# Will this change to a Trainium2 kernel pass its check?

The kernel runs 3 model parts in a row (vith, minicpm2, bitnet) on the 8 cores of one Trainium2 chip. It is written with Tile and Bass and kept as a source tree under src/, which a build step joins into one file. The check builds it, runs it in the instruction-level simulator with the race detector on, and compares the outputs with a reference. The source before the change passes.

## The change

~~~diff
--- a/src/common/rows.py
+++ b/src/common/rows.py
@@ -1,15 +1,18 @@
 from src.common.section import wait
 def turn(k, out, y, banks):
     nc, tiles, n = k.nc, y.shape[1], y.shape[2]
+    free = {}
     for i, (b, lo) in enumerate(zip(banks, range(0, tiles, 8))):
         w = min(8, tiles - lo)
+        if b in free:
+            wait(nc.tensor, *free[b])
         ps = k.bank16(b, n, w * 128)
         for t in range(w):
             tr = nc.tensor.transpose(ps[:, t * 128 : (t + 1) * 128], y[:, lo + t, :], k.sb["ident"][:])
         v = k.pe.mark(tr)
         name, line, engine, copy = ("act", k.act, nc.scalar, nc.scalar.copy) if i % 2 == 0 else ("dve", k.dve, nc.vector, nc.vector.tensor_copy)
         wait(engine, k.pe, v)
-        line.mark(copy(out[:, lo * 128 : (lo + w) * 128], ps))
+        free[b] = line, line.mark(copy(out[:, lo * 128 : (lo + w) * 128], ps))
         k.finish(pe=["ident", b, *k.named(y)], **{name: [b, *k.named(out)]})
         yield
 
--- a/src/common/stream.py
+++ b/src/common/stream.py
@@ -1,5 +1,5 @@
 from src.common.section import section
-RING = 4
+RING = 6
 class Load:
     def __init__(self, name, src, stage, view=lambda t: t[:], cut=1):
         self.name, self.src, self.stage, self.view, self.cut = name, src, stage, view, cut
@@ -36,11 +36,13 @@
         for _ in range(count):
             with section(self.k, f"load_{self.issued}"):
                 self._issue()
-    def beside(self, count):
+    def beside(self, count, each=1):
         k = self.k
-        for _ in range(count):
+        while count > 0:
             if k.pe.count:
                 k.nc.sync.wait_ge(k.pe.sem, k.pe.count)
-            self._issue()
+            for _ in range(min(each, count)):
+                self._issue()
+            count -= each
             yield
 
--- a/src/schedule.py
+++ b/src/schedule.py
@@ -26,26 +26,26 @@
     weave(k, "warm_start", warm(k, 3, 1, 8))
 def _vith(k, stream):
     k.stage = "v_qkv"
-    weave(k, "v_qkv0", v_qkv.run(k, V0), (stream.beside(6), 0, 1))
-    weave(k, "v_qkv1", v_qkv.run(k, V1), (stream.beside(6), 0, 1))
+    weave(k, "v_qkv0", v_qkv.run(k, V0), (stream.beside(8, 2), 0, 1))
+    weave(k, "v_qkv1", v_qkv.run(k, V1), (stream.beside(9, 2), 0, 1))
     weave(k, "m_tables", m_tables.turn(k))
     weave(k, "b_tables", b_tables.build(k))
     k.stage = "v_attn"
-    weave(k, "v_attn0", v_attention.run(k, V0), (stream.beside(6), 0, 1), (warm(k, 0, 6, 3), 0, 1))
+    weave(k, "v_attn0", v_attention.run(k, V0), (stream.beside(10, 2), 0, 1), (warm(k, 0, 6, 3), 0, 1))
     weave(k, "v_oproj0", v_oproj.run(k, V0))
     v_oproj.share(k, V0)
-    weave(k, "v_attn1", v_attention.run(k, V1), (stream.beside(2), 0, 1), (warm(k, 0, 6, 3), 0, 1))
+    weave(k, "v_attn1", v_attention.run(k, V1), (stream.beside(8, 2), 0, 1), (warm(k, 0, 6, 3), 0, 1))
     weave(k, "v_norm0", v_norms.second(k, V0), (v_oproj.run(k, V1, banks=(0, 1, 3, 4)), 0, 1))
     v_norms.share(k, V0)
     v_oproj.share(k, V1)
     weave(k, "b_keys", b_cache.turns(k, [(lo, min(60, lo + 8), 3 + i % 5, i % 2 == 0) for i, lo in enumerate(range(0, 60, 8))]), (m_mlp.clear(k), 4, 1))
     k.stage = "v_mlp"
-    weave(k, "v_up0", v_mlp.up(k, V0, banks=(0, 1, 3, 4, 5), lag=4), (v_norms.second(k, V1), 1, 1), (stream.beside(6), 0, 1))
+    weave(k, "v_up0", v_mlp.up(k, V0, banks=(0, 1, 3, 4, 5), lag=4), (v_norms.second(k, V1), 1, 1))
     v_norms.share(k, V1)
-    weave(k, "v_down0", v_mlp.down(k, V0), (stream.beside(3), 0, 1))
+    weave(k, "v_down0", v_mlp.down(k, V0))
     v_oproj.share(k, V0)
-    weave(k, "v_up1", v_mlp.up(k, V1), (stream.beside(4), 0, 1))
-    weave(k, "v_down1", v_mlp.down(k, V1, every=5), (_v0_to_m(k), 0, 1), (stream.beside(2), 0, 1))
+    weave(k, "v_up1", v_mlp.up(k, V1))
+    weave(k, "v_down1", v_mlp.down(k, V1, every=5), (_v0_to_m(k), 2, 1))
     m_norms.share(k, A)
     m_norms.share(k, B)
     v_oproj.share(k, V1)
@@ -59,26 +59,26 @@
 def _minicpm2(k, stream):
     k.stage = "m_ab"
     weave(k, "m_qkva", warm(k, 3, 1, 8), (m_qkv.run(k, A), 0, 1), (m_norms.keep_input(k, A), 0, 1))
-    weave(k, "m_attna", m_attention.run(k, A), (m_qkv.run(k, B), 0, 1), (stream.beside(5), 0, 1))
+    weave(k, "m_attna", m_attention.run(k, A), (m_qkv.run(k, B), 0, 1), (stream.beside(8, 2), 0, 1), (v_output.turn(k, V0, (2, 2)), 0, 1))
+    v_output.store(k, V0)
     weave(k, "m_oproja", m_oproj.run(k, A))
     m_oproj.share(k, A)
-    weave(k, "m_firstc", _v1_to_m(k), (stream.beside(2), 0, 1), (m_norms.keep_input(k, B), 3, 1))
+    weave(k, "m_firstc", _v1_to_m(k), (m_norms.keep_input(k, B), 3, 1))
     m_norms.share(k, C)
     weave(k, "m_attnb0", m_attention.run(k, B, (0,)), (warm(k, 0, 4, 2), 0, 1))
     weave(k, "m_norm2a", m_norms.second(k, A), (m_norms.keep_input(k, C), 2, 1))
     m_norms.share(k, A)
-    weave(k, "m_attnb1", m_attention.run(k, B, (1,)), (v_output.turn(k, V0, (1, 2)), 0, 1), (warm(k, 0, 4, 3), 0, 1))
-    v_output.store(k, V0)
-    weave(k, "m_gatea", m_mlp.gate_up(k, A, every=12, lag=1), (m_attention.run(k, B, (2,)), 0, 1), (stream.beside(6), 0, 1))
+    weave(k, "m_attnb1", m_attention.run(k, B, (1,)), (v_output.turn(k, V1, (1, 2)), 0, 1), (warm(k, 0, 4, 3), 0, 1))
+    v_output.store(k, V1)
+    weave(k, "m_gatea", m_mlp.gate_up(k, A, every=12, lag=1), (m_attention.run(k, B, (2,)), 0, 1), (stream.beside(5), 0, 1))
     weave(k, "m_downa", m_mlp.down(k, A))
     m_oproj.share(k, A)
     weave(k, "m_oprojb", m_oproj.run(k, B, banks=(0, 1, 3, 4)))
     m_oproj.share(k, B)
-    weave(k, "m_qkvc", m_qkv.run(k, C), (v_output.turn(k, V1, (6, 7)), 0, 1))
+    weave(k, "m_qkvc", m_qkv.run(k, C))
     k.stage = "m_c"
     weave(k, "b_first", _a_to_bitnet(k))
     b_norms.share(k)
-    v_output.store(k, V1)
     weave(k, "m_attnc0", m_attention.run(k, C, (0,)), (m_output.turn(k, A, (1, 2)), 0, 1), (warm(k, 0, 4, 3), 0, 1))
 def _a_to_bitnet(k):
     yield from m_output.finish(k, A)
@@ -110,19 +110,19 @@
     b_norms.share(k)
     m_oproj.share(k, B)
     weave(k, "m_gatec0", m_mlp.gate_up(k, C, 0, 2, every=12), (stream.beside(4), 0, 1))
-    weave(k, "b_gate", b_mlp.gate(k), (stream.beside(4), 0, 1))
-    weave(k, "b_up", b_mlp.up(k), (m_output.finish(k, B), 1, 1))
+    weave(k, "m_finb", m_output.finish(k, B))
+    weave(k, "b_gate", b_mlp.gate(k), (m_output.turn(k, B, (6, 7)), 1, 1), (stream.beside(4), 0, 1))
+    m_output.store(k, B)
+    weave(k, "b_up", b_mlp.up(k))
     b_mlp.share(k)
     v_output.to_dram(k)
-    m_output.to_dram(k, A)
+    m_output.to_dram(k, A, B)
     k.stage = "tail"
-    weave(k, "m_gatec1", m_mlp.gate_up(k, C, 2, 4, every=12), (m_output.turn(k, B, (6, 7)), 0, 1))
+    weave(k, "m_gatec1", m_mlp.gate_up(k, C, 2, 4, every=12))
     weave(k, "b_down", b_down.run(k))
     b_down.store(k)
     weave(k, "m_downc", m_mlp.down(k, C, banks=(0, 1, 3, 4)))
     m_oproj.share(k, C)
-    m_output.store(k, B)
-    m_output.to_dram(k, B)
     weave(k, "m_finc", m_output.finish(k, C))
     weave(k, "m_rowsc", m_output.turn(k, C, (6, 7)))
     m_output.store_last(k, C)
--- a/src/vith/plan.py
+++ b/src/vith/plan.py
@@ -38,7 +38,7 @@
         (f"v_part{_n}", (128, CORES, TILES * _w), BF16, "v_attn", "v_mlp" if _p is V0 else "m_ab"),
         (f"v_rs{_n}", (128, CORES, TILES * _w), BF16, "start", "v_mlp" if _p is V0 else "m_ab"),
         (f"v_hid{_n}", (128, HID_TILES, _p.count), BF16, "v_mlp", "v_mlp"),
-        (f"v_y{_n}", (128, TILES, _w), BF16, "v_mlp", "m_ab" if _p is V0 else "m_c"),
+        (f"v_y{_n}", (128, TILES, _w), BF16, "v_mlp", "m_ab"),
     ]
 def _rows(name, p=128):
     return lambda k: k.ins[name][:, :].rearrange("(t p) m -> p t m", p=p)
~~~

## Review

The diff rewrites the bank handling of turn in src/common/rows.py, adding a free map and a wait on nc.tensor before a bank is reused. This look reads the whole file: what does turn mark, wait on and finish?

~~~text
$ cat -n src/common/rows.py | sed -n '1,60p'
1	from src.common.section import wait
2	def turn(k, out, y, banks):
3	    nc, tiles, n = k.nc, y.shape[1], y.shape[2]
4	    for i, (b, lo) in enumerate(zip(banks, range(0, tiles, 8))):
5	        w = min(8, tiles - lo)
6	        ps = k.bank16(b, n, w * 128)
7	        for t in range(w):
8	            tr = nc.tensor.transpose(ps[:, t * 128 : (t + 1) * 128], y[:, lo + t, :], k.sb["ident"][:])
9	        v = k.pe.mark(tr)
10	        name, line, engine, copy = ("act", k.act, nc.scalar, nc.scalar.copy) if i % 2 == 0 else ("dve", k.dve, nc.vector, nc.vector.tensor_copy)
11	        wait(engine, k.pe, v)
12	        line.mark(copy(out[:, lo * 128 : (lo + w) * 128], ps))
13	        k.finish(pe=["ident", b, *k.named(y)], **{name: [b, *k.named(out)]})
14	        yield
~~~

The file is 14 lines: turn writes a bank on nc.tensor, copies it on scalar or vector by the parity of i, and calls k.finish with named tiles. The diff hands banks (2, 2) to v_output.turn beside m_attna. This look reads the schedule: which weaves surround each moved v_output.turn call?

~~~text
$ cat -n src/schedule.py | sed -n '1,80p'
1	from src.bitnet import cache as b_cache, down as b_down, mix as b_mix, mlp as b_mlp, norms as b_norms, oproj as b_oproj, qkv as b_qkv, rope as b_rope, scores as b_scores, tables as b_tables
2	from src.common import consts, vectors
3	from src.common.matmul import warm
4	from src.common.parts import A, B, C, V0, V1
5	from src.common.section import weave
6	from src.minicpm2 import attention as m_attention, mlp as m_mlp, norms as m_norms, oproj as m_oproj, output as m_output, qkv as m_qkv, tables as m_tables
7	from src.vith import attention as v_attention, embed, mlp as v_mlp, norms as v_norms, oproj as v_oproj, output as v_output, qkv as v_qkv
8	STAGES = ["start", "v_qkv", "v_attn", "v_mlp", "m_ab", "m_c", "b_attn", "b_oproj", "b_mlp", "tail", "end"]
9	def _start(k, stream):
10	    embed.load(k)
11	    embed.load_vectors(k)
12	    weave(k, "vectors_clear", vectors.clear(k))
13	    consts.build(k)
14	    stream.now(3)
15	    vectors.load(k)
16	    weave(k, "embed", embed.turn(k))
17	    for half in (V0, V1):
18	        weave(k, f"v_first{half.name}", v_norms.first(k, half))
19	        v_norms.share(k, half)
20	    m_tables.load(k, k.nc.sync)
21	    b_tables.load(k, k.nc.sync)
22	    m_tables.build(k)
23	    weave(k, "vectors", vectors.turn(k, 3))
24	    for half in (V0, V1):
25	        weave(k, f"v_bias{half.name}", v_norms.add_bias(k, half, "vith_b_o"))
26	    weave(k, "warm_start", warm(k, 3, 1, 8))
27	def _vith(k, stream):
28	    k.stage = "v_qkv"
29	    weave(k, "v_qkv0", v_qkv.run(k, V0), (stream.beside(6), 0, 1))
30	    weave(k, "v_qkv1", v_qkv.run(k, V1), (stream.beside(6), 0, 1))
31	    weave(k, "m_tables", m_tables.turn(k))
32	    weave(k, "b_tables", b_tables.build(k))
33	    k.stage = "v_attn"
34	    weave(k, "v_attn0", v_attention.run(k, V0), (stream.beside(6), 0, 1), (warm(k, 0, 6, 3), 0, 1))
35	    weave(k, "v_oproj0", v_oproj.run(k, V0))
36	    v_oproj.share(k, V0)
37	    weave(k, "v_attn1", v_attention.run(k, V1), (stream.beside(2), 0, 1), (warm(k, 0, 6, 3), 0, 1))
38	    weave(k, "v_norm0", v_norms.second(k, V0), (v_oproj.run(k, V1, banks=(0, 1, 3, 4)), 0, 1))
39	    v_norms.share(k, V0)
40	    v_oproj.share(k, V1)
41	    weave(k, "b_keys", b_cache.turns(k, [(lo, min(60, lo + 8), 3 + i % 5, i % 2 == 0) for i, lo in enumerate(range(0, 60, 8))]), (m_mlp.clear(k), 4, 1))
42	    k.stage = "v_mlp"
43	    weave(k, "v_up0", v_mlp.up(k, V0, banks=(0, 1, 3, 4, 5), lag=4), (v_norms.second(k, V1), 1, 1), (stream.beside(6), 0, 1))
44	    v_norms.share(k, V1)
45	    weave(k, "v_down0", v_mlp.down(k, V0), (stream.beside(3), 0, 1))
46	    v_oproj.share(k, V0)
47	    weave(k, "v_up1", v_mlp.up(k, V1), (stream.beside(4), 0, 1))
48	    weave(k, "v_down1", v_mlp.down(k, V1, every=5), (_v0_to_m(k), 0, 1), (stream.beside(2), 0, 1))
49	    m_norms.share(k, A)
50	    m_norms.share(k, B)
51	    v_oproj.share(k, V1)
52	def _v0_to_m(k):
53	    yield from v_output.finish(k, V0)
54	    for part in (A, B):
55	        yield from m_norms.first(k, part, k.dve.count)
56	def _v1_to_m(k):
57	    yield from v_output.finish(k, V1)
58	    yield from m_norms.first(k, C, k.dve.count)
59	def _minicpm2(k, stream):
60	    k.stage = "m_ab"
61	    weave(k, "m_qkva", warm(k, 3, 1, 8), (m_qkv.run(k, A), 0, 1), (m_norms.keep_input(k, A), 0, 1))
62	    weave(k, "m_attna", m_attention.run(k, A), (m_qkv.run(k, B), 0, 1), (stream.beside(5), 0, 1))
63	    weave(k, "m_oproja", m_oproj.run(k, A))
64	    m_oproj.share(k, A)
65	    weave(k, "m_firstc", _v1_to_m(k), (stream.beside(2), 0, 1), (m_norms.keep_input(k, B), 3, 1))
66	    m_norms.share(k, C)
67	    weave(k, "m_attnb0", m_attention.run(k, B, (0,)), (warm(k, 0, 4, 2), 0, 1))
68	    weave(k, "m_norm2a", m_norms.second(k, A), (m_norms.keep_input(k, C), 2, 1))
69	    m_norms.share(k, A)
70	    weave(k, "m_attnb1", m_attention.run(k, B, (1,)), (v_output.turn(k, V0, (1, 2)), 0, 1), (warm(k, 0, 4, 3), 0, 1))
71	    v_output.store(k, V0)
72	    weave(k, "m_gatea", m_mlp.gate_up(k, A, every=12, lag=1), (m_attention.run(k, B, (2,)), 0, 1), (stream.beside(6), 0, 1))
73	    weave(k, "m_downa", m_mlp.down(k, A))
74	    m_oproj.share(k, A)
75	    weave(k, "m_oprojb", m_oproj.run(k, B, banks=(0, 1, 3, 4)))
76	    m_oproj.share(k, B)
77	    weave(k, "m_qkvc", m_qkv.run(k, C), (v_output.turn(k, V1, (6, 7)), 0, 1))
78	    k.stage = "m_c"
79	    weave(k, "b_first", _a_to_bitnet(k))
80	    b_norms.share(k)
~~~

The diff moves v_output and m_output calls and shortens the life of v_y in src/vith/plan.py. This look lists the lines of src/ that name the tiles v_y, m_row and the functions of the output modules: where are these functions called, and which tiles do they name?

~~~text
$ grep -rnE 'v_y|v_row|v_out|m_row|m_out|def (turn|store|to_dram|store_last|finish|bank16|named|mark|wait|weave)\b' src
src/main.py:10:RECEIVERS = ("v_hall", "v_rs", "m_hall", "m_rs", "b_hall", "b_mine", "b_xs", "b_hidall", "b_outall", "m_rowsall")
src/main.py:17:    k.dram = {"v_out": nc.dram_tensor("v_out", [512, 1280], BF16, addr_space="Shared"), "m_out": nc.dram_tensor("m_out", [512, 1536], BF16, addr_space="Shared")}
src/minicpm2/output.py:4:    return k.sb[{"a": "m_rowsa", "b": "rows0", "c": "rows1"}[part.name]][0 : part.width, :]
src/minicpm2/output.py:5:def finish(k, part):
src/minicpm2/output.py:8:def turn(k, part, banks):
src/minicpm2/output.py:10:def store(k, part):
src/minicpm2/output.py:11:    exchange.rows_everywhere(k, k.dram["m_out"][:, :], _rows(k, part), (part,))
src/minicpm2/output.py:12:def to_dram(k, *parts):
src/minicpm2/output.py:14:    k.nc.sync.dma_start(k.outs[1][rows, :], k.dram["m_out"][rows, :], cond=k.is_rank0)
src/minicpm2/output.py:15:def store_last(k, part):
src/minicpm2/output.py:16:    exchange.gather(k, k.sb["m_rowsall"][:], _rows(k, part))
src/minicpm2/output.py:17:    k.nc.sync.dma_start(k.outs[1][part.cols, :].rearrange("(r n) f -> n r f", n=part.width), k.sb["m_rowsall"][:])
src/minicpm2/tables.py:17:def turn(k):
src/minicpm2/plan.py:32:    ("m_rowsall", (32, CORES, WIDTH), BF16, "tail", "end"),
src/minicpm2/plan.py:33:    ("m_rowsa", (12, WIDTH), BF16, "m_c", "end"),
src/minicpm2/norms.py:7:    return k.sb[f"v_y{half.name}"][:, :, slots]
src/schedule.py:6:from src.minicpm2 import attention as m_attention, mlp as m_mlp, norms as m_norms, oproj as m_oproj, output as m_output, qkv as m_qkv, tables as m_tables
src/schedule.py:7:from src.vith import attention as v_attention, embed, mlp as v_mlp, norms as v_norms, oproj as v_oproj, output as v_output, qkv as v_qkv
src/schedule.py:53:    yield from v_output.finish(k, V0)
src/schedule.py:57:    yield from v_output.finish(k, V1)
src/schedule.py:70:    weave(k, "m_attnb1", m_attention.run(k, B, (1,)), (v_output.turn(k, V0, (1, 2)), 0, 1), (warm(k, 0, 4, 3), 0, 1))
src/schedule.py:71:    v_output.store(k, V0)
src/schedule.py:77:    weave(k, "m_qkvc", m_qkv.run(k, C), (v_output.turn(k, V1, (6, 7)), 0, 1))
src/schedule.py:81:    v_output.store(k, V1)
src/schedule.py:82:    weave(k, "m_attnc0", m_attention.run(k, C, (0,)), (m_output.turn(k, A, (1, 2)), 0, 1), (warm(k, 0, 4, 3), 0, 1))
src/schedule.py:84:    yield from m_output.finish(k, A)
src/schedule.py:92:    m_output.store(k, A)
src/schedule.py:114:    weave(k, "b_up", b_mlp.up(k), (m_output.finish(k, B), 1, 1))
src/schedule.py:116:    v_output.to_dram(k)
src/schedule.py:117:    m_output.to_dram(k, A)
src/schedule.py:119:    weave(k, "m_gatec1", m_mlp.gate_up(k, C, 2, 4, every=12), (m_output.turn(k, B, (6, 7)), 0, 1))
src/schedule.py:124:    m_output.store(k, B)
src/schedule.py:125:    m_output.to_dram(k, B)
src/schedule.py:126:    weave(k, "m_finc", m_output.finish(k, C))
src/schedule.py:127:    weave(k, "m_rowsc", m_output.turn(k, C, (6, 7)))
src/schedule.py:128:    m_output.store_last(k, C)
src/common/norm.py:66:    row, ps = k.sb[f"nm_row_{tag}"][:, 0:n], k.bank(STAT_BANK, 128, n, col0=256)
src/common/norm.py:78:    k.finish(pe=[STAT_BANK, "ones", f"nm_sq_{tag}"], act=[STAT_BANK, "eps", f"nm_row_{tag}"], dve=[f"nm_row_{tag}", f"nm_xg_{tag}", *k.named(out, *([bias] if bias is not None else []))])
src/common/section.py:6:    def mark(self, inst):
src/common/section.py:10:def wait(engine, line, count):
(65 lines in all)
~~~

The schedule.py lines printed by the listing and the grep showed each old position of the moved calls, and minicpm2/output.py line 4 showed that m_output's part B uses rows0 and part C rows1. The diff moves v_output.turn and m_output.turn in time, so this look asks: which tiles does v_output.turn write, and what do its finish, store and to_dram use?

~~~text
$ cat -n src/vith/output.py | sed -n '1,30p'
1	from src.common import exchange, norm, residual, rows
2	from src.common.parts import A, B, C, V0
3	from src.vith.config import WIDTH
4	def _rows(k, part):
5	    return k.sb[f"rows{part.name}"][:, 0:WIDTH]
6	def finish(k, part):
7	    n = part.name
8	    yield from residual.add(k, k.sb[f"v_x{n}"][:], k.sb[f"v_rs{n}"][:], norm.BANK, copy16=k.sb[f"v_y{n}"][:], keep=False)
9	def turn(k, part, banks):
10	    yield from rows.turn(k, _rows(k, part), k.sb[f"v_y{part.name}"][:], banks)
11	def store(k, part):
12	    exchange.rows_everywhere(k, k.dram["v_out"][:, :], _rows(k, part), (A, B) if part is V0 else (C,))
13	def to_dram(k):
14	    k.nc.sync.dma_start(k.outs[0][:, :], k.dram["v_out"][:, :], cond=k.is_rank0)
~~~

minicpm2/output.py line 4 named rows0 and rows1 for parts B and C, and the stream RING rises from 4 to 6 in the diff. This look asks: where are rows0, rows1, the ring slots and the banks used or sized in src/?

~~~text
$ grep -rnE 'rows[01]|rows\{|RING|ring|\.beside|\.now\(|stream\.|def rows_everywhere|STAT_BANK =|bank16\(' src
src/minicpm2/output.py:4:    return k.sb[{"a": "m_rowsa", "b": "rows0", "c": "rows1"}[part.name]][0 : part.width, :]
src/minicpm2/tables.py:24:        ps = k.bank16(c, 128, 512)
src/minicpm2/plan.py:34:    ("rows0", (32, WIDTH), BF16, "m_ab", "end"),
src/minicpm2/plan.py:35:    ("rows1", (32, WIDTH), BF16, "m_ab", "end"),
src/minicpm2/qkv.py:31:    ps = k.bank16(bank, rows, len(tiles) * DIM)
src/schedule.py:14:    stream.now(3)
src/schedule.py:29:    weave(k, "v_qkv0", v_qkv.run(k, V0), (stream.beside(6), 0, 1))
src/schedule.py:30:    weave(k, "v_qkv1", v_qkv.run(k, V1), (stream.beside(6), 0, 1))
src/schedule.py:34:    weave(k, "v_attn0", v_attention.run(k, V0), (stream.beside(6), 0, 1), (warm(k, 0, 6, 3), 0, 1))
src/schedule.py:37:    weave(k, "v_attn1", v_attention.run(k, V1), (stream.beside(2), 0, 1), (warm(k, 0, 6, 3), 0, 1))
src/schedule.py:43:    weave(k, "v_up0", v_mlp.up(k, V0, banks=(0, 1, 3, 4, 5), lag=4), (v_norms.second(k, V1), 1, 1), (stream.beside(6), 0, 1))
src/schedule.py:45:    weave(k, "v_down0", v_mlp.down(k, V0), (stream.beside(3), 0, 1))
src/schedule.py:47:    weave(k, "v_up1", v_mlp.up(k, V1), (stream.beside(4), 0, 1))
src/schedule.py:48:    weave(k, "v_down1", v_mlp.down(k, V1, every=5), (_v0_to_m(k), 0, 1), (stream.beside(2), 0, 1))
src/schedule.py:62:    weave(k, "m_attna", m_attention.run(k, A), (m_qkv.run(k, B), 0, 1), (stream.beside(5), 0, 1))
src/schedule.py:65:    weave(k, "m_firstc", _v1_to_m(k), (stream.beside(2), 0, 1), (m_norms.keep_input(k, B), 3, 1))
src/schedule.py:72:    weave(k, "m_gatea", m_mlp.gate_up(k, A, every=12, lag=1), (m_attention.run(k, B, (2,)), 0, 1), (stream.beside(6), 0, 1))
src/schedule.py:91:    weave(k, "m_attnc1", m_attention.run(k, C, (1,)), (stream.beside(5), 0, 1), (warm(k, 0, 4, 2), 0, 1))
src/schedule.py:100:    weave(k, "m_oprojc", m_oproj.run(k, C, banks=(0, 1, 3, 4)), (stream.beside(4), 0, 1))
src/schedule.py:102:    weave(k, "m_gateb1", m_mlp.gate_up(k, B, 2, 4, every=12), (stream.beside(4), 0, 1))
src/schedule.py:107:    weave(k, "m_downb", m_mlp.down(k, B, banks=(0, 1, 3, 4)), (stream.beside(2), 0, 1))
src/schedule.py:112:    weave(k, "m_gatec0", m_mlp.gate_up(k, C, 0, 2, every=12), (stream.beside(4), 0, 1))
src/schedule.py:113:    weave(k, "b_gate", b_mlp.gate(k), (stream.beside(4), 0, 1))
src/common/norm.py:3:BANK, STAT_BANK = 2, 7
src/common/stream.py:2:RING = 4
src/common/stream.py:20:        self.ring = [k.tc.alloc_semaphore(f"load{i}") for i in range(RING)]
src/common/stream.py:26:        slot = self.issued % RING
src/common/stream.py:27:        sem, before = self.ring[slot], self.counts.get(slot, 0)
src/common/rows.py:6:        ps = k.bank16(b, n, w * 128)
src/common/vectors.py:30:    ps = k.bank16(bank, 128, TOTAL)
src/common/attention.py:4:RING = 3
src/common/attention.py:10:def run(k, units, p_ring, stat, mixes, by_act):
src/common/attention.py:27:        if u - RING in turned:
src/common/attention.py:28:            wait(act, k.pe, turned[u - RING])
src/common/attention.py:29:        p = p_ring[0 : unit.rows, u % RING, 0 : unit.keys]
src/common/attention.py:33:        p = p_ring[0 : unit.rows, u % RING, :]
src/common/attention.py:40:        ps = k.bank16(T_BANKS[u % 2], 128, len(unit.starts) * unit.rows)
src/common/attention.py:46:        src = k.bank16(T_BANKS[u % 2], 128, len(unit.starts) * unit.rows).rearrange("p (c n) -> p c n", n=unit.rows)
src/common/exchange.py:18:def rows_everywhere(k, out, rows, parts):
src/common/kernel.py:11:    def bank16(self, i, rows, cols, row0=0, col0=0):
(50 lines in all)
~~~

The grep named src/common/section.py lines 6 and 10 as mark and wait, the calls that the new lines of turn use. This look asks: what do mark, wait, weave and section do, and how does a wait by count order two engines?

~~~text
$ cat -n src/common/section.py | sed -n '1,70p'
1	from contextlib import contextmanager
2	SETS = 3
3	class Line:
4	    def __init__(self, tc, name):
5	        self.sem, self.count = tc.alloc_semaphore(name), 0
6	    def mark(self, inst):
7	        inst.then_inc(self.sem, 1)
8	        self.count += 1
9	        return self.count
10	def wait(engine, line, count):
11	    if count:
12	        engine.wait_ge(line.sem, count)
13	class Lines:
14	    def __init__(self, tc):
15	        self.sets = [{n: Line(tc, f"{n}{i}") for n in ("pe", "act", "dve", "pool")} for i in range(SETS)]
16	        self.turn = 0
17	    def next(self):
18	        self.turn += 1
19	        lines = self.sets[self.turn % SETS]
20	        for line in lines.values():
21	            line.count = 0
22	        return lines
23	@contextmanager
24	def section(k, name):
25	    lines = k.lines.next()
26	    k.pe, k.act, k.dve, k.pool = (lines[n] for n in ("pe", "act", "dve", "pool"))
27	    k.done = {}
28	    with k.tc.tile_critical(name=name, done=k.done):
29	        yield
30	        for line in lines.values():
31	            if line.count:
32	                k.done.setdefault((line.sem, line.count), [])
33	def weave(k, name, main, *others):
34	    with section(k, name):
35	        for i, _ in enumerate(main):
36	            for stage, first, every in others:
37	                if i >= first and (i - first) % every == 0:
38	                    next(stage, None)
39	        for stage, _, _ in others:
40	            for _ in stage:
41	                pass
~~~

Lines 3 to 41 of section.py showed that a wait is a greater-or-equal test on one counter, and that weave drains each side generator. vith/output.py lines 5 to 10 showed that v_y and rows are used. The diff changes the depth of the load stream, so this look asks: what does the stream's issue wait on?

~~~text
$ cat -n src/common/stream.py | sed -n '1,50p'
1	from src.common.section import section
2	RING = 4
3	class Load:
4	    def __init__(self, name, src, stage, view=lambda t: t[:], cut=1):
5	        self.name, self.src, self.stage, self.view, self.cut = name, src, stage, view, cut
6	    def pieces(self):
7	        return [(self, i) for i in range(self.cut)]
8	    def operands(self, k, i):
9	        dst, src = self.view(k.sb[self.name]), self.src(k)
10	        if self.cut == 1:
11	            return dst, src
12	        n = dst.shape[1]
13	        lo, hi = i * n // self.cut, (i + 1) * n // self.cut
14	        return dst[:, lo:hi], src[:, lo:hi]
15	class Stream:
16	    def __init__(self, k, loads, stages):
17	        self.k, self.stages = k, stages
18	        self.queue = [piece for load in loads for piece in load.pieces()]
19	        self.issued, self.counts = 0, {}
20	        self.ring = [k.tc.alloc_semaphore(f"load{i}") for i in range(RING)]
21	    def _issue(self):
22	        k, (load, i) = self.k, self.queue.pop(0)
23	        assert self.stages.index(load.stage) <= self.stages.index(k.stage), f"{load.name} is not due in {k.stage}"
24	        if self.counts.get("section") is not k.done:
25	            self.counts = {"section": k.done}
26	        slot = self.issued % RING
27	        sem, before = self.ring[slot], self.counts.get(slot, 0)
28	        if before:
29	            k.nc.sync.wait_ge(sem, before)
30	        dst, src = load.operands(k, i)
31	        k.nc.sync.dma_start(dst, src).then_inc(sem, 16)
32	        self.counts[slot] = before + 16
33	        k.done.setdefault((sem, before + 16), []).append(k.sb[load.name][:])
34	        self.issued += 1
35	    def now(self, count):
36	        for _ in range(count):
37	            with section(self.k, f"load_{self.issued}"):
38	                self._issue()
39	    def beside(self, count):
40	        k = self.k
41	        for _ in range(count):
42	            if k.pe.count:
43	                k.nc.sync.wait_ge(k.pe.sem, k.pe.count)
44	            self._issue()
45	            yield
~~~

section.py set the weave order; the diff puts v_output.turn on bank 2 beside m_attna and m_output.turn on banks 6 and 7 beside b_gate. This look asks: which PSUM banks do the attention, qkv, gate and down code name, and which loads with which stage are built with Load?

~~~text
$ grep -rnE 'BANKS? *=|BANKS,|banks=|bank = |\.bank\(|T_BANKS|Load\(|def _?(gate|up|run|share)\(' src
src/minicpm2/mlp.py:6:BANKS = (0, 1)
src/minicpm2/mlp.py:34:    yield from pipeline(k, groups, BANKS, take, every, lag)
src/minicpm2/mlp.py:35:    k.finish(pe=[*BANKS, "m_wgate", "m_wup", f"m_hall{n}"], act=[*BANKS, "m_gate"], dve=[*BANKS, "m_gate", f"m_hid{n}"])
src/minicpm2/mlp.py:41:def down(k, part, every=None, banks=BANKS):
src/minicpm2/plan.py:63:    Load("m_wqkv", _tiles("minicpm2_w_q", cols=slice(0, 128)), "v_qkv", _part(0, 128)),
src/minicpm2/plan.py:64:    Load("m_wqkv", _tiles("minicpm2_w_k"), "v_qkv", _part(128, 192)),
src/minicpm2/plan.py:65:    Load("m_wqkv", _tiles("minicpm2_w_q", cols=slice(128, 192)), "v_qkv", _part(192, 256)),
src/minicpm2/plan.py:66:    Load("m_wqkv", _tiles("minicpm2_w_v"), "v_qkv", _part(256, 320)),
src/minicpm2/plan.py:67:    Load("m_wo01", lambda k: k.ins["minicpm2_w_o"][0:128, :], "v_attn"),
src/minicpm2/plan.py:68:    Load("m_wo2", lambda k: k.ins["minicpm2_w_o"][128:192, :], "v_attn", lambda t: t[0:64, :]),
src/minicpm2/plan.py:69:    Load("m_wgate", _tiles("minicpm2_w_gate"), "v_attn", cut=4),
src/minicpm2/plan.py:70:    Load("m_wup", _tiles("minicpm2_w_up"), "v_attn", cut=4),
src/minicpm2/plan.py:71:    Load("m_wdown", lambda k: k.ins["minicpm2_w_down"][0:384, :].rearrange("(t p) m -> p t m", p=128), "v_attn", lambda t: t[:, 0:3, :], cut=3),
src/minicpm2/plan.py:72:    Load("m_wdown", lambda k: k.ins["minicpm2_w_down"][384:480, :], "v_attn", lambda t: t[32:128, 3, :]),
src/minicpm2/attention.py:19:        ps = k.bank(bank, DIM, part.count, row0=row)
src/minicpm2/attention.py:27:def run(k, part, heads=range(HEADS)):
src/minicpm2/qkv.py:7:    ps = k.bank(bank, rows, part.count)
src/minicpm2/qkv.py:20:    ps = k.bank(bank, 128, n)
src/minicpm2/qkv.py:37:def run(k, part):
src/minicpm2/qkv.py:55:    ps = k.bank(1, 128, part.count)
src/minicpm2/norms.py:8:def share(k, part):
src/minicpm2/oproj.py:3:BANKS = (0, 1)
src/minicpm2/oproj.py:4:def run(k, part, banks=BANKS):
src/minicpm2/oproj.py:12:def share(k, part):
src/schedule.py:38:    weave(k, "v_norm0", v_norms.second(k, V0), (v_oproj.run(k, V1, banks=(0, 1, 3, 4)), 0, 1))
src/schedule.py:43:    weave(k, "v_up0", v_mlp.up(k, V0, banks=(0, 1, 3, 4, 5), lag=4), (v_norms.second(k, V1), 1, 1), (stream.beside(6), 0, 1))
src/schedule.py:75:    weave(k, "m_oprojb", m_oproj.run(k, B, banks=(0, 1, 3, 4)))
src/schedule.py:100:    weave(k, "m_oprojc", m_oproj.run(k, C, banks=(0, 1, 3, 4)), (stream.beside(4), 0, 1))
src/schedule.py:107:    weave(k, "m_downb", m_mlp.down(k, B, banks=(0, 1, 3, 4)), (stream.beside(2), 0, 1))
src/schedule.py:122:    weave(k, "m_downc", m_mlp.down(k, C, banks=(0, 1, 3, 4)))
src/schedule.py:129:def run(k, stream):
src/common/norm.py:3:BANK, STAT_BANK = 2, 7
src/common/norm.py:30:    mean = k.bank(STAT_BANK, 128, n)
src/common/norm.py:66:    row, ps = k.sb[f"nm_row_{tag}"][:, 0:n], k.bank(STAT_BANK, 128, n, col0=256)
src/common/attention.py:3:S_BANKS, T_BANKS = (3, 4, 5), (6, 7)
src/common/attention.py:6:    return (*S_BANKS[: len(units)], *T_BANKS[: len(units)])
src/common/attention.py:10:def run(k, units, p_ring, stat, mixes, by_act):
src/common/attention.py:20:        scored[u] = k.pe.mark(unit.score(k.bank(S_BANKS[u % 3], unit.rows, unit.keys)))
src/common/attention.py:23:        ps = k.bank(S_BANKS[u % 3], unit.rows, unit.keys)
src/common/attention.py:40:        ps = k.bank16(T_BANKS[u % 2], 128, len(unit.starts) * unit.rows)
(102 lines in all)
~~~

stream.py line 23 showed that a load issued before its stage is refused; the third grep showed m loads for v_qkv and v_attn, not those ahead of them, nor gate's banks. Hazards: loads 16 to 20 in v_qkv early, bank 2 shared in m_attna, banks 6 and 7 in b_gate, v_y1 cut, rows0 reuse. What are the vith loads?

~~~text
$ cat -n src/vith/plan.py | sed -n '1,80p'
1	from src.common.hw import BF16, CORES, F32, MESH, OWN, TOKENS
2	from src.common.parts import HALVES, V0
3	from src.common.stream import Load
4	from src.vith.config import DIM, HEADS, HIDDEN, HID_TILES, MINE, TILES, WIDTH
5	SHARDS = {
6	    **{f"vith_w_{n}": (None, MESH) for n in ("q", "k", "v", "up")},
7	    **{f"vith_b_{n}": (MESH,) for n in ("q", "k", "v", "up")},
8	    "vith_w_o": (MESH, None),
9	    "vith_w_down": (MESH, None),
10	}
11	ENTRIES = [
12	    ("v_wq", (128, TILES, MINE), BF16, "start", "v_qkv"),
13	    ("v_wk", (128, TILES, MINE), BF16, "start", "v_qkv"),
14	    ("v_wv", (128, TILES, MINE), BF16, "start", "v_qkv"),
15	    ("v_wo", (DIM, HEADS, WIDTH), BF16, "start", "v_attn"),
16	    ("v_wup", (128, TILES, HIDDEN), BF16, "start", "v_mlp"),
17	    ("v_wdown", (128, HID_TILES, WIDTH), BF16, "start", "v_mlp"),
18	    ("v_ga", (128, TILES), BF16, "start", "start"),
19	    ("v_ba", (128, TILES), BF16, "start", "start"),
20	    ("v_xtok", (OWN, WIDTH), BF16, "start", "start"),
21	    ("v_xperm", (128, TILES, OWN), BF16, "start", "start"),
22	    ("v_q", (DIM, HEADS, TOKENS), BF16, "v_qkv", "v_attn"),
23	    ("v_k", (DIM, HEADS, TOKENS), BF16, "v_qkv", "v_attn"),
24	    ("v_vt", (DIM, HEADS, TOKENS), BF16, "v_qkv", "v_qkv"),
25	    ("v_v", (128, 4, MINE), BF16, "v_qkv", "v_attn"),
26	    ("v_p", (128, 3, TOKENS), BF16, "v_attn", "v_attn"),
27	    ("v_stat", (128, 8, 4), F32, "v_attn", "v_attn"),
28	]
29	for _p in HALVES:
30	    _n, _w = _p.name, _p.width
31	    ENTRIES += [
32	        (f"v_x{_n}", (128, TILES, _w), F32, "start", "m_ab"),
33	        (f"v_h{_n}", (128, TILES, _w), BF16, "start", "v_mlp"),
34	        (f"v_x16{_n}", (128, TILES, _w), BF16, "v_attn", "v_mlp"),
35	        (f"v_hall{_n}", (128, CORES, TILES * _w), BF16, "start", "v_mlp"),
36	        (f"v_pt{_n}", (128, HEADS, 4, _p.count), BF16, "v_attn", "v_attn"),
37	        (f"v_mix{_n}", (DIM, HEADS, _p.count), BF16, "v_attn", "v_attn"),
38	        (f"v_part{_n}", (128, CORES, TILES * _w), BF16, "v_attn", "v_mlp" if _p is V0 else "m_ab"),
39	        (f"v_rs{_n}", (128, CORES, TILES * _w), BF16, "start", "v_mlp" if _p is V0 else "m_ab"),
40	        (f"v_hid{_n}", (128, HID_TILES, _p.count), BF16, "v_mlp", "v_mlp"),
41	        (f"v_y{_n}", (128, TILES, _w), BF16, "v_mlp", "m_ab" if _p is V0 else "m_c"),
42	    ]
43	def _rows(name, p=128):
44	    return lambda k: k.ins[name][:, :].rearrange("(t p) m -> p t m", p=p)
45	def _perm(name):
46	    return lambda k: k.ins[name][:, :].rearrange("(p t) m -> p t m", t=TILES)
47	LOADS = [
48	    Load("v_wv", _perm("vith_w_v"), "start"),
49	    Load("v_wq", _perm("vith_w_q"), "start"),
50	    Load("v_wk", _perm("vith_w_k"), "start"),
51	    Load("v_wo", _rows("vith_w_o", DIM), "start"),
52	    Load("v_wup", _rows("vith_w_up"), "start", cut=5),
53	    Load("v_wdown", _rows("vith_w_down"), "start", cut=5),
54	]
~~~

vith/plan.py lines 47 to 54 hold 3 + 1 + 5 + 5 = 14 pieces, while with the diff 3 + 8 + 9 = 20 are issued by the end of v_qkv1, the first 3 in the start stage. Grep results named src/main.py; in which order does it join the load lists?

~~~text
$ cat -n src/main.py | sed -n '1,60p'
1	from src.bitnet import plan as bitnet
2	from src.common import consts, exchange, norm, vectors
3	from src.common.arena import Arena
4	from src.common.hw import BF16
5	from src.common.kernel import Kernel
6	from src.common.stream import Stream
7	from src.minicpm2 import plan as minicpm2
8	from src.schedule import STAGES, run
9	from src.vith import plan as vith
10	RECEIVERS = ("v_hall", "v_rs", "m_hall", "m_rs", "b_hall", "b_mine", "b_xs", "b_hidall", "b_outall", "m_rowsall")
11	def input_shard_spec():
12	    return {**vith.SHARDS, **minicpm2.SHARDS, **bitnet.SHARDS}
13	def tile_stack_vith_minicpm2_bitnet_kernel(tc, ins, outs):
14	    nc = tc.nc
15	    arena = Arena(nc, consts.ENTRIES + vectors.ENTRIES + norm.ENTRIES + vith.ENTRIES + minicpm2.ENTRIES + bitnet.ENTRIES, STAGES)
16	    k = Kernel(tc, ins, outs, arena)
17	    k.dram = {"v_out": nc.dram_tensor("v_out", [512, 1280], BF16, addr_space="Shared"), "m_out": nc.dram_tensor("m_out", [512, 1536], BF16, addr_space="Shared")}
18	    receivers = [name for name in arena.sb if name.startswith(RECEIVERS)]
19	    with tc.manual_schedule(), exchange.opened(k, [*receivers, *k.dram.values()]):
20	        run(k, Stream(k, vith.LOADS + bitnet.KEYS + minicpm2.LOADS + bitnet.LOADS, STAGES))
~~~

main.py line 20 puts bitnet.KEYS between the 14 vith pieces and the minicpm2 loads, so the reckoning of the twentieth piece stands open. The names KEYS and Load lead to the bitnet folder. How many pieces and which stages do its loads have, and which banks does its gate use?

~~~text
$ grep -rnE 'KEYS|Load\(|b_k|BANKS|bank' src/bitnet
src/bitnet/down.py:10:    ps = k.bank(BANK, SEQS, OUT_COLS)
src/bitnet/mix.py:10:    pn = k.bank(NEW_BANK, 128, COLS)
src/bitnet/mix.py:16:    out = k.bank(MIX_BANK, 128, COLS)
src/bitnet/mlp.py:12:    ps = k.bank(GATE_BANK, SEQS, HIDDEN)
src/bitnet/mlp.py:22:    ps = k.bank(UP_BANK, SEQS, HIDDEN)
src/bitnet/mlp.py:26:    turned = k.bank16(TURN_BANK, HID, HID_TILES * SEQS)
src/bitnet/rope.py:9:    ps = k.bank16(TURN_BANK, 128, slots * MINE)
src/bitnet/rope.py:16:    rot = k.bank(ROT_BANK, 128, turned * MINE)
src/bitnet/rope.py:20:    v = k.dve.mark(nc.vector.tensor_copy(sb["b_k"][:].rearrange("p s n -> p (s n)"), rot[:, COLS:]))
src/bitnet/rope.py:22:    k.dve.mark(nc.vector.tensor_tensor(columns(sb["b_prod"][:]), by_pair(sb["b_q"][:]), each_group(sb["b_k"][:]), op=ALU.mult))
src/bitnet/rope.py:25:        dve=[TURN_BANK, ROT_BANK, "b_t", "b_q", "b_k", "b_prod"],
src/bitnet/plan.py:10:    ("b_kraw", (128, PAIRS, DIM), BF16, "v_qkv", "v_mlp"),
src/bitnet/plan.py:11:    ("b_kt", (128, PAIRS, PAST), BF16, "v_attn", "b_attn"),
src/bitnet/plan.py:32:    ("b_k", (128, KV, MINE), F32, "b_attn", "b_attn"),
src/bitnet/plan.py:56:KEYS = [Load("b_kraw", _pairs("bitnet_k_past"), "v_qkv", cut=6)]
src/bitnet/plan.py:58:    Load("b_wqkv", _tiles("bitnet_w_q"), "m_ab", _part(0, Q_COLS), cut=5),
src/bitnet/plan.py:59:    Load("b_wqkv", _tiles("bitnet_w_k"), "m_ab", _part(Q_COLS, KV_END)),
src/bitnet/plan.py:60:    Load("b_wqkv", _tiles("bitnet_w_v"), "m_ab", _part(KV_END, QKV)),
src/bitnet/plan.py:61:    Load("b_v", _pairs("bitnet_v_past"), "m_ab", cut=6),
src/bitnet/plan.py:62:    Load("b_wo", _tiles("bitnet_w_o"), "b_attn", cut=5),
src/bitnet/plan.py:63:    Load("b_wgate", _tiles("bitnet_w_gate"), "b_oproj", cut=5),
src/bitnet/plan.py:64:    Load("b_wup", _tiles("bitnet_w_up"), "b_oproj", cut=5),
src/bitnet/plan.py:65:    Load("b_wdown", _tiles("bitnet_w_down", HID), "b_mlp", cut=8),
src/bitnet/cache.py:4:    for lo, hi, bank, by_act in jobs:
src/bitnet/cache.py:6:        if bank in free:
src/bitnet/cache.py:7:            wait(nc.tensor, *free[bank])
src/bitnet/cache.py:8:        ps = k.bank16(bank, 128, (hi - lo) * 128)
src/bitnet/cache.py:10:            tr = nc.tensor.transpose(ps[:, c * 128 : (c + 1) * 128], k.sb["b_kraw"][:, lo + c, :], k.sb["ident"][:])
src/bitnet/cache.py:12:        free[bank] = line, line.mark(copy(k.sb["b_kt"][:, lo:hi, :].rearrange("p c s -> p (c s)"), ps))
src/bitnet/cache.py:13:        k.finish(pe=[bank, "b_kraw", "ident"], **{"act" if by_act else "dve": [bank, "b_kt"]})
src/bitnet/scores.py:6:    def __init__(self, k, i, key_bank, row_bank, turn_bank):
src/bitnet/scores.py:8:        self.st = k.bank(key_bank, 128, HALF)
src/bitnet/scores.py:9:        self.rows = k.bank(row_bank, HALF, PAST + 1)
src/bitnet/scores.py:10:        self.turned = k.bank16(turn_bank, 128, HALF)
src/bitnet/scores.py:11:        self.new = k.bank16(turn_bank, 1, HALF, col0=512)
src/bitnet/scores.py:18:            mm = k.nc.tensor.matmul(self.st[:, c : c + 4], lhsT=k.sb["b_kt"][:, pair, :], rhs=q[:, b, h, :], start=True, stop=True)
src/bitnet/scores.py:48:def run(k, key_banks, row_banks, turn_banks):
src/bitnet/scores.py:49:    first, second = (_Half(k, i, key_banks[i], row_banks[i], turn_banks[i]) for i in range(2))
src/bitnet/scores.py:64:    banks = (*key_banks, *row_banks, *turn_banks)
src/bitnet/scores.py:66:        pe=[*banks, "b_kt", "b_q", "b_prod", "one32", "b_st", "ident32", "ident", "b_p"],
(45 lines in all)
~~~

plan.py line 56 gives six b_kraw pieces for v_qkv: 14 + 6 = 20 meets 3 + 8 + 9, then 18 minicpm2 pieces meet 10 + 8, and 7 + 6 meet 8 + 5, closing early loads. For the bank hazards: which banks do the finish lists of minicpm2 and GATE_BANK's definition name?

~~~text
$ grep -rnE 'pe=\[.*"m_|"m_wqkv"\]|GATE_BANK|part, [0-7]\b|\(k, [0-7], [a-z]|bank in|in .*\([0-7], [0-7]|, [0-7], [0-7], [a-z]' src
src/minicpm2/tables.py:11:    for b in (0, 64):
src/minicpm2/tables.py:30:    k.finish(pe=[0, 1, "m_trig", "ident"], dve=["m_trig", "m_p"], act=[0, 1, "m_cos", "m_sin"])
src/minicpm2/mlp.py:35:    k.finish(pe=[*BANKS, "m_wgate", "m_wup", f"m_hall{n}"], act=[*BANKS, "m_gate"], dve=[*BANKS, "m_gate", f"m_hid{n}"])
src/minicpm2/attention.py:41:        pe=[*banks, *names, *(["m_q01"] if set(heads) - {2} else []), *(["m_kq"] if set(heads) - {1} else []), *(["m_k2"] if set(heads) - {0} else []), "m_v", "ident", "causal"],
src/minicpm2/qkv.py:9:        mm = k.nc.tensor.matmul(ps, lhsT=k.sb["m_wqkv"][:, t, lo : lo + rows], rhs=h[:, :, t, :], start=t == 0, stop=t == TILES - 1)
src/minicpm2/qkv.py:39:    ps1, v = _product(k, part, 0, 128, 128)
src/minicpm2/qkv.py:40:    raw1, cos1 = _first_term(k, part, 1, ps1, v)
src/minicpm2/qkv.py:42:    ps0, v = _product(k, part, 1, 128, 0)
src/minicpm2/qkv.py:43:    raw0, cos0 = _first_term(k, part, 0, ps0, v)
src/minicpm2/qkv.py:46:    turned1 = _cross_term(k, part, 1, 0, raw1)
src/minicpm2/qkv.py:48:    psv, v = _product(k, part, 1, DIM, 256)
src/minicpm2/qkv.py:53:    turned0 = _cross_term(k, part, 0, 0, raw0)
src/minicpm2/qkv.py:61:    _turn_values(k, part, 0, copied)
src/minicpm2/qkv.py:63:        pe=[0, 1, f"m_hall{part.name}", "m_wqkv", "m_turn", "m_raw", "m_kq", "m_vt", "swap", "ident"],
src/schedule.py:41:    weave(k, "b_keys", b_cache.turns(k, [(lo, min(60, lo + 8), 3 + i % 5, i % 2 == 0) for i, lo in enumerate(range(0, 60, 8))]), (m_mlp.clear(k), 4, 1))
src/schedule.py:96:    weave(k, "b_scores", b_scores.run(k, (2, 3), (4, 5), (6, 7)), (m_mlp.gate_up(k, B, 0, 2, every=12), 0, 1))
src/schedule.py:102:    weave(k, "m_gateb1", m_mlp.gate_up(k, B, 2, 4, every=12), (stream.beside(4), 0, 1))
src/schedule.py:112:    weave(k, "m_gatec0", m_mlp.gate_up(k, C, 0, 2, every=12), (stream.beside(4), 0, 1))
src/schedule.py:119:    weave(k, "m_gatec1", m_mlp.gate_up(k, C, 2, 4, every=12), (m_output.turn(k, B, (6, 7)), 0, 1))
src/common/matmul.py:10:        if bank in free:
src/vith/embed.py:24:    first, v = _turn(k, 0, lambda t: perm[:, t, :])
src/vith/embed.py:30:    second, v = _turn(k, 1, lambda t: xt[:, t * 128 : (t + 1) * 128])
src/vith/qkv.py:32:        pe=[0, 1, 2, f"v_hall{part.name}", "v_wq", "v_wk", "v_wv", "v_vt", "ident"],
src/bitnet/tables.py:5:        for at in (0, 64):
src/bitnet/mlp.py:6:GATE_BANK, UP_BANK, TURN_BANK = 4, 5, 6
src/bitnet/mlp.py:12:    ps = k.bank(GATE_BANK, SEQS, HIDDEN)
src/bitnet/mlp.py:18:    k.finish(pe=[GATE_BANK, "b_ht", "b_wgate"], dve=["b_ht", "b_hall"], act=[GATE_BANK, "b_ht", "b_hall", "b_relu"])
src/bitnet/cache.py:6:        if bank in free:
~~~

The grep showed that minicpm2/qkv.py line 63 finishes PSUM banks 0 and 1, with no bank 2, and bitnet/mlp.py line 6 sets GATE_BANK to 4, so banks 6 and 7 stay apart from the gate. The bank taken at minicpm2/attention.py line 19 was not shown. Does the changed kernel pass the check?

## Verdict

1. The change issues loads earlier with six ring semaphores, moves output turns, and turns V0 through bank 2 twice.
2. Loads: stream.py line 23 refuses early stages. vith/plan.py gives 14 pieces and bitnet/plan.py line 56 six: 20 = 3 + 8 + 9. The 18 minicpm2 pieces match 10 + 8, the next 13 match 8 + 5. Closed. Within one section, ring reuse still waits for the slot's earlier count (stream.py lines 24 to 32).
3. Bank 2 reuse: formerly two banks needed no wait. Now nc.tensor waits for the first copy's mark before transposing again; section.py line 12 waits on that count, and the copy precedes it in issue order, so no cycle appears. Closed.
4. Bank 2 neighbours in m_attna: m_qkv holds 0 and 1 (qkv.py line 63); attention scores and turns hold 3 to 7 (common/attention.py line 3). The bank at minicpm2/attention.py line 19 was not read; open, likely not 2.
5. b_gate uses bank 4 (bitnet/mlp.py line 6); m_output.turn uses 6 and 7. Closed.
6. v_y1 ends in m_ab; its turn now runs in m_attnb1, before the m_c stage. Closed for that reader.
7. rows0 and rows1 are rewritten after the V stores in program order; the exchange code was not read, so that ordering is open, likely tracked by Tile.
8. Step 4 weighs most; it likely comes out safe.

Forecast: passes.

## The check

~~~text
tile_stack_vith_minicpm2_bitnet.py: 50 modules, 1683 lines
Relative error of output 0 in the simulator: 3.357e-03
Relative error of output 1 in the simulator: 3.805e-03
Relative error of output 2 in the simulator: 6.495e-03
1 passed
~~~

## What the pass rests on

The check passed, with relative errors 3.357e-03, 3.805e-03 and 6.495e-03. The diff's new wait in rows.turn is the candidate, but nc.tensor may wait on scalar elsewhere between the two turns. Which waits does the attention loop of common/attention.py, named by the T_BANKS grep, put on nc.tensor?

~~~text
$ cat -n src/common/attention.py | sed -n '1,65p'
1	from src.common.hw import ALU, FN, X
2	from src.common.section import wait
3	S_BANKS, T_BANKS = (3, 4, 5), (6, 7)
4	RING = 3
5	def banks(units):
6	    return (*S_BANKS[: len(units)], *T_BANKS[: len(units)])
7	class Unit:
8	    def __init__(self, rows, keys, score, starts, store):
9	        self.rows, self.keys, self.score, self.starts, self.store = rows, keys, score, starts, store
10	def run(k, units, p_ring, stat, mixes, by_act):
11	    pe, dve, act = k.nc.tensor, k.nc.vector, k.nc.scalar
12	    n = len(units)
13	    scored, peaked, exped, normed, turned, stored = ({} for _ in range(6))
14	    free = {}
15	    ident = k.sb["ident"]
16	    def score(u):
17	        unit = units[u]
18	        if u - 3 in exped:
19	            wait(pe, k.act, exped[u - 3])
20	        scored[u] = k.pe.mark(unit.score(k.bank(S_BANKS[u % 3], unit.rows, unit.keys)))
21	    def peak(u):
22	        unit, st = units[u], stat[0 : units[u].rows, u, :]
23	        ps = k.bank(S_BANKS[u % 3], unit.rows, unit.keys)
24	        wait(dve, k.pe, scored[u])
25	        peaked[u] = k.dve.mark(dve.reduce_max(st[:, 0:1], ps, axis=X, negate=True))
26	        wait(act, k.dve, peaked[u])
27	        if u - RING in turned:
28	            wait(act, k.pe, turned[u - RING])
29	        p = p_ring[0 : unit.rows, u % RING, 0 : unit.keys]
30	        exped[u] = k.act.mark(act.activation(p, ps, FN.Exp, bias=st[:, 0:1], accum_out=st[:, 1:2]))
31	    def turn(u):
32	        unit, st = units[u], stat[0 : units[u].rows, u, :]
33	        p = p_ring[0 : unit.rows, u % RING, :]
34	        wait(dve, k.act, exped[u])
35	        wait(dve, k.dve, k.dve.mark(dve.reciprocal(st[:, 2:3], st[:, 1:2])))
36	        normed[u] = k.dve.mark(dve.tensor_scalar(p[:, 0 : unit.keys], p[:, 0 : unit.keys], st[:, 2:3], None, op0=ALU.mult))
37	        if u % 2 in free:
38	            wait(pe, *free[u % 2])
39	        wait(pe, k.dve, normed[u])
40	        ps = k.bank16(T_BANKS[u % 2], 128, len(unit.starts) * unit.rows)
41	        for c, at in enumerate(unit.starts):
42	            tr = pe.transpose(ps[:, c * unit.rows : (c + 1) * unit.rows], p[:, at : at + 128], ident[0 : unit.rows, 0 : unit.rows])
43	        turned[u] = k.pe.mark(tr)
44	    def store(u):
45	        unit = units[u]
46	        src = k.bank16(T_BANKS[u % 2], 128, len(unit.starts) * unit.rows).rearrange("p (c n) -> p c n", n=unit.rows)
47	        line, engine, copy = (k.act, act, act.copy) if by_act(u) else (k.dve, dve, dve.tensor_copy)
48	        wait(engine, k.pe, turned[u])
49	        stored[u] = free[u % 2] = (line, line.mark(copy(unit.store, src)))
50	    def mix(u):
51	        for v in range(max(0, u - 1), u + 1):
52	            wait(pe, *stored[v])
53	        free[u % 2] = mixes[u](T_BANKS[u % 2])
54	    score(0)
55	    for step in range(n + 2):
56	        if step + 1 < n:
57	            score(step + 1)
58	        if step < n:
59	            peak(step)
60	        yield
61	        if 0 <= step - 1 < n:
62	            turn(step - 1)
63	        if 0 <= step - 2 < n:
64	            store(step - 2)
65	            if step - 2 in mixes:
~~~

In m_attna, section.py lines 35 to 38 step m_qkv of B, the stream and then v_output.turn after each attention step, so m_qkv also puts instructions on nc.tensor between the two turns. Which waits does minicpm2/qkv.py, named by the finish grep, place on nc.tensor and at which step?

~~~text
$ cat -n src/minicpm2/qkv.py | sed -n '1,68p'
1	from src.common.hw import ALU
2	from src.common.section import wait
3	from src.minicpm2.config import DIM, PART_TILES, TILES, TILE_SIZES, TILE_STARTS
4	OUT = ("m_q01", "m_kq")
5	def _product(k, part, bank, rows, lo):
6	    h = k.sb[f"m_hall{part.name}"][:].rearrange("p r (t n) -> p r t n", n=part.width)
7	    ps = k.bank(bank, rows, part.count)
8	    for t in range(TILES):
9	        mm = k.nc.tensor.matmul(ps, lhsT=k.sb["m_wqkv"][:, t, lo : lo + rows], rhs=h[:, :, t, :], start=t == 0, stop=t == TILES - 1)
10	    return ps, k.pe.mark(mm)
11	def _first_term(k, part, i, ps, v):
12	    nc, sb, n = k.nc, k.sb, part.count
13	    wait(nc.scalar, k.pe, v)
14	    raw = k.act.mark(nc.scalar.copy(sb["m_raw"][:, i, 0:n], ps))
15	    wait(nc.vector, k.act, raw)
16	    t1 = k.dve.mark(nc.vector.scalar_tensor_tensor(sb["m_t1"][:, i, 0:n], ps, sb["m_scale"][:, i : i + 1], sb["m_cos"][:, part.cols], op0=ALU.mult, op1=ALU.mult))
17	    return raw, t1
18	def _cross_term(k, part, i, bank, raw):
19	    nc, sb, n = k.nc, k.sb, part.count
20	    ps = k.bank(bank, 128, n)
21	    wait(nc.tensor, k.act, raw)
22	    v = k.pe.mark(nc.tensor.matmul(ps, lhsT=sb["m_turn"][:], rhs=sb["m_raw"][:, i, 0:n], start=True, stop=True))
23	    wait(nc.vector, k.pe, v)
24	    v = k.dve.mark(nc.vector.scalar_tensor_tensor(sb["m_t2"][:, i, 0:n], ps, sb["m_scale"][:, i : i + 1], sb["m_sin"][:, part.cols], op0=ALU.mult, op1=ALU.mult))
25	    wait(nc.vector, k.dve, v)
26	    return k.dve.mark(nc.vector.tensor_tensor(sb[OUT[i]][:, part.cols], sb["m_t1"][:, i, 0:n], sb["m_t2"][:, i, 0:n], op=ALU.add))
27	def _turn_values(k, part, bank, copied):
28	    nc, sb = k.nc, k.sb
29	    tiles = PART_TILES[part.name]
30	    rows = TILE_SIZES[tiles[0]]
31	    ps = k.bank16(bank, rows, len(tiles) * DIM)
32	    wait(nc.tensor, k.act, copied)
33	    for i, c in enumerate(tiles):
34	        tr = nc.tensor.transpose(ps[:, i * DIM : (i + 1) * DIM], sb["m_vt"][:, TILE_STARTS[c] : TILE_STARTS[c] + rows], sb["ident"][0:DIM, 0:DIM])
35	    wait(nc.vector, k.pe, k.pe.mark(tr))
36	    k.dve.mark(nc.vector.tensor_copy(sb["m_v"][0:rows, tiles[0] : tiles[-1] + 1, :], ps.rearrange("p (c d) -> p c d", d=DIM)))
37	def run(k, part):
38	    nc, sb = k.nc, k.sb
39	    ps1, v = _product(k, part, 0, 128, 128)
40	    raw1, cos1 = _first_term(k, part, 1, ps1, v)
41	    yield
42	    ps0, v = _product(k, part, 1, 128, 0)
43	    raw0, cos0 = _first_term(k, part, 0, ps0, v)
44	    yield
45	    wait(nc.tensor, k.dve, cos1)
46	    turned1 = _cross_term(k, part, 1, 0, raw1)
47	    wait(nc.tensor, k.dve, cos0)
48	    psv, v = _product(k, part, 1, DIM, 256)
49	    wait(nc.scalar, k.pe, v)
50	    copied = k.act.mark(nc.scalar.copy(sb["m_vt"][:, part.cols], psv))
51	    yield
52	    wait(nc.tensor, k.dve, turned1)
53	    turned0 = _cross_term(k, part, 0, 0, raw0)
54	    wait(nc.tensor, k.act, copied)
55	    ps = k.bank(1, 128, part.count)
56	    v = k.pe.mark(nc.tensor.matmul(ps, lhsT=sb["swap"][0:64, :], rhs=sb["m_kq"][0:64, part.cols], start=True, stop=True))
57	    wait(nc.scalar, k.pe, v)
58	    k.act.mark(nc.scalar.copy(sb["m_k2"][64:128, part.cols], ps[64:128, :]))
59	    yield
60	    wait(nc.tensor, k.dve, turned0)
61	    _turn_values(k, part, 0, copied)
62	    k.finish(
63	        pe=[0, 1, f"m_hall{part.name}", "m_wqkv", "m_turn", "m_raw", "m_kq", "m_vt", "swap", "ident"],
64	        act=[0, 1, "m_raw", "m_vt", "m_k2"],
65	        dve=[0, 1, "m_t1", "m_t2", "m_q01", "m_kq", "m_v", "m_cos", "m_sin", "m_scale"],
66	    )
67	    yield
~~~

Step 4 of the verdict left open which bank minicpm2/attention.py line 19 takes. This look asks: which bank holds the mix?

~~~text
$ cat -n src/minicpm2/attention.py | sed -n '1,48p'
1	from src.common import attention
2	from src.common.section import wait
3	from src.minicpm2.config import DIM, HEADS, PART_TILES, TILE_SIZES, TILE_STARTS
4	def _operands(sb, j):
5	    if j == 0:
6	        return sb["m_q01"][0:64, :], sb["m_kq"][0:64, :]
7	    return (sb["m_q01"] if j == 1 else sb["m_kq"])[64:128, :], sb["m_k2"][64:128, :]
8	def _score(k, j, at, rows):
9	    sb, pe, end = k.sb, k.nc.tensor, at + rows
10	    q, key = _operands(sb, j)
11	    def go(ps):
12	        pe.matmul(ps, lhsT=q[:, at:end], rhs=key[:, 0:end], start=True, stop=False)
13	        return pe.matmul(ps[:, at:end], lhsT=sb["ident"][0:rows, 0:rows], rhs=sb["causal"][0:rows, 0:rows], start=False, stop=True)
14	    return go
15	def _mix(k, part, j):
16	    sb, nc, n = k.sb, k.nc, part.name
17	    row = 64 if j == 1 else 0
18	    def go(bank):
19	        ps = k.bank(bank, DIM, part.count, row0=row)
20	        last = PART_TILES[n][-1]
21	        for c in range(last + 1):
22	            rows, lo = TILE_SIZES[c], max(0, TILE_STARTS[c] - part.first)
23	            mm = nc.tensor.matmul(ps[:, lo:], lhsT=sb["m_v"][0:rows, c, :], rhs=sb[f"m_pt{n}"][0:rows, j, c, lo:], start=c == 0, stop=c == last)
24	        wait(nc.vector, k.pe, k.pe.mark(mm))
25	        return k.dve, k.dve.mark(nc.vector.tensor_copy(sb[f"m_mix{2 if j == 2 else '01'}{n}"][row : row + DIM, :], ps))
26	    return go
27	def run(k, part, heads=range(HEADS)):
28	    sb, n = k.sb, part.name
29	    units, mixes = [], {}
30	    for j in heads:
31	        for i in PART_TILES[n]:
32	            at, rows = TILE_STARTS[i], TILE_SIZES[i]
33	            store = sb[f"m_pt{n}"][:, j, 0 : i + 1, at - part.first : at - part.first + rows]
34	            units.append(attention.Unit(rows, at + rows, _score(k, j, at, rows), TILE_STARTS[0 : i + 1], store))
35	        mixes[len(units) - 1] = _mix(k, part, j)
36	    if 2 in heads:
37	        k.dve.mark(k.nc.vector.memset(sb[f"m_mix2{n}"][64:128, :], 0.0))
38	    yield from attention.run(k, units, sb["m_p"], sb["m_stat"], mixes, by_act=lambda u: u % 2 == 0)
39	    banks, names = attention.banks(units), [f"m_pt{n}", "m_p", "m_stat"]
40	    k.finish(
41	        pe=[*banks, *names, *(["m_q01"] if set(heads) - {2} else []), *(["m_kq"] if set(heads) - {1} else []), *(["m_k2"] if set(heads) - {0} else []), "m_v", "ident", "causal"],
42	        act=[*banks, *names],
43	        dve=[*banks, *names, *[f"m_mix{m}{n}" for m in ("01", "2") if set(heads) & ({0, 1} if m == "01" else {2})]],
44	    )
45	    yield
~~~

All three reads decide it: mixes take T_BANKS, so bank 2 holds no mix (common/attention.py line 53), and between the two turns nc.tensor meets score of unit 2 and _product on bank 1. Does the run fail once the new wait in rows.turn is gone?

The wait of nc.tensor on free[b] in rows.turn orders the second batch of transposes into bank 2 after the scalar copy that reads the first batch out of it. V0 is turned with banks (2, 2) beside m_attna. Between the two batches nc.tensor issues score of unit 2 and the second _product of m_qkv, which wait for no later scalar mark. Without the wait the transposes into columns 0 to 256 of bank 2 are unordered with the scalar copy that reads the same columns, so the kernel should fail with a data race.

~~~diff
--- a/src/common/rows.py
+++ b/src/common/rows.py
@@ -4,8 +4,6 @@
     free = {}
     for i, (b, lo) in enumerate(zip(banks, range(0, tiles, 8))):
         w = min(8, tiles - lo)
-        if b in free:
-            wait(nc.tensor, *free[b])
         ps = k.bank16(b, n, w * 128)
         for t in range(w):
             tr = nc.tensor.transpose(ps[:, t * 128 : (t + 1) * 128], y[:, lo + t, :], k.sb["ident"][:])
~~~

Likely a data race: the race detector raises RaceCondition in the run, naming a tensor-engine transpose write into PSUM bank 2 against the scalar copy reading it, at rows.py in section m_attna.

~~~text
tile_stack_vith_minicpm2_bitnet.py: 50 modules, 1681 lines
E   concourse.bass_interp.WorkerRaceCondition: Worker process crashed during simulation: 1 (exit code 1), 2 (exit code 1), 3 (exit code 1), 4 (exit code 1), 5 (exit code 1), 7 (exit code 1), 8 (exit code 1)
E   Worker 1 raised bass_rust.PsumBankConflict: PSUM bank conflict (core 0): PE WRITE(bank2) and the earlier Activation READ(bank2) both use PSUM bank 2, partitions 0-31, and nothing orders them: the earlier instruction is Activation instruction #75 and engine PE is only synchronized with Activation instructions through #72. Two engines may not access one 2048-byte PSUM bank within the same 32-partition quadrant at the same time, reads included and whether or not their bytes overlap (here partitions 0-31 on Activation and 0-31 on PE): the bank is one single-ported RAM per partition and the hardware does not arbitrate. On trn2 the NEFF runs to completion and NRT reports TRAINIUM_NC_ERROR_TYPE_PSUM_COLLISION (NRT_EXEC_COMPLETED_WITH_ERR, code 1004), a colliding read can return corrupted data and a colliding Activation or DVE write is mostly dropped; measured for every pairing of a PE write, an Activation read or write and a DVE read or write in one block, clean across quadrants and across banks. Order the two with a semaphore wait, or put them on different banks. (neuron-cc's scheduler
E   Prior Instruction I-1794 : ACT TensorCopy wait:S[pe2]>=28 out=[dt.bfloat16@timed_kernel/rows0_181_set:[[1536, 32], [1, 1024]]] in=[dt.bfloat16@bank2_set:[[1024, 32], [1, 1024]]]  update:S[act2]++1 layer=timed_kernel
E   Current Instruction I-1820 :  PE Matmult out=[dt.bfloat16@bank2_set:[[1024, 32], [1, 128]]] in=[dt.bfloat16@timed_kernel/ident_94_set:[[128, 128], [1, 128]], dt.bfloat16@timed_kernel/v_y0_147_set+256:[[320, 128], [1, 32]]] start_tensor_calc=True stop_tensor_calc=True is_transpose=True tile_size=(128, 32) tile_position=(0, 0)  layer=timed_kernel
E   Prior READ AP: PhysicalAccessPattern(ap=[[1024, 32], [1, 1024]], offset=0, dtype=dt.bfloat16, dynamic_ap_info=None, memref='bank2', memsetref='bank2_set', shape_register=None, bass_ap=None)
E   Current WRITE AP: PhysicalAccessPattern(ap=[[1024, 32], [1, 128]], offset=0, dtype=dt.bfloat16, dynamic_ap_info=None, memref='bank2', memsetref='bank2_set', shape_register=None, bass_ap=None)
E   Prior Instruction Traceback:
E     File "test_sim_stack_vith_minicpm2_bitnet.py", line 1161, in test_tile_stack_vith_minicpm2_bitnet
E       _rtest()
E     File "test_sim_stack_vith_minicpm2_bitnet.py", line 867, in test_tile_stack_vith_minicpm2_bitnet
E       _ret = tile_stack_vith_minicpm2_bitnet_kernel(tc, ins, outs)
E     File "src/main.py:20, in tile_stack_vith_minicpm2_bitnet_kernel
E       schedule__run(k, common_stream__Stream(k, vith_plan__LOADS + bitnet_plan__KEYS + minicpm2_plan__LOADS + bitnet_plan__LOADS, schedule__STAGES))
E     File "src/schedule.py:133, in schedule__run
E       schedule___minicpm2(k, stream)
E     File "src/schedule.py:62, in schedule___minicpm2
E       common_section__weave(k, "m_attna", minicpm2_attention__run(k, common_parts__A), (minicpm2_qkv__run(k, common_parts__B), 0, 1), (stream.beside(8, 2), 0, 1), (vith_output__turn(k, common_parts__V0, (2, 2)), 0, 1))
E     File "src/common/section.py:38, in common_section__weave
E       next(stage, None)
E     File "src/vith/output.py:10, in vith_output__turn
E       yield from common_rows__turn(k, vith_output___rows(k, part), k.sb[f"v_y{part.name}"][:], banks)
E     File "src/common/rows.py:13, in common_rows__turn
E       free[b] = line, line.mark(copy(out[:, lo * 128 : (lo + w) * 128], ps))
E   Current Instruction Traceback:
E     File "test_sim_stack_vith_minicpm2_bitnet.py", line 1161, in test_tile_stack_vith_minicpm2_bitnet
E       _rtest()
E     File "test_sim_stack_vith_minicpm2_bitnet.py", line 867, in test_tile_stack_vith_minicpm2_bitnet
E       _ret = tile_stack_vith_minicpm2_bitnet_kernel(tc, ins, outs)
E     File "src/main.py:20, in tile_stack_vith_minicpm2_bitnet_kernel
E       schedule__run(k, common_stream__Stream(k, vith_plan__LOADS + bitnet_plan__KEYS + minicpm2_plan__LOADS + bitnet_plan__LOADS, schedule__STAGES))
E     File "src/schedule.py:133, in schedule__run
E       schedule___minicpm2(k, stream)
E     File "src/schedule.py:62, in schedule___minicpm2
E       common_section__weave(k, "m_attna", minicpm2_attention__run(k, common_parts__A), (minicpm2_qkv__run(k, common_parts__B), 0, 1), (stream.beside(8, 2), 0, 1), (vith_output__turn(k, common_parts__V0, (2, 2)), 0, 1))
E     File "src/common/section.py:38, in common_section__weave
E       next(stage, None)
E     File "src/vith/output.py:10, in vith_output__turn
E       yield from common_rows__turn(k, vith_output___rows(k, part), k.sb[f"v_y{part.name}"][:], banks)
E     File "src/common/rows.py:9, in common_rows__turn
E       tr = nc.tensor.transpose(ps[:, t * 128 : (t + 1) * 128], y[:, lo + t, :], k.sb["ident"][:])
E   (The other workers' errors are in this exception's `raised`, and on stderr.)
1 failed
~~~

## Why

In src/schedule.py, m_attna now turns v_y0 with banks (2, 2), so the second batch of transposes in src/common/rows.py writes the PSUM bank that the scalar copy of the first batch into rows0 reads. The new wait on free[b] holds nc.tensor until that copy's mark. With only this wait removed, the run failed: worker 1 raised PsumBankConflict for a PE write to bank2 that nothing ordered after the earlier Activation read. The runs do not isolate the load counts, the ring of six, the shorter v_y1 or the moved stores.

In these runs, turning V0's two batches through bank 2 failed without a wait on the first copy and held with it, while the source before the change passed with the batches in banks 1 and 2 and no such wait in rows.turn.

Read before the verdict: src/common/rows.py:1-60, src/schedule.py:1-80, src/vith/output.py:1-30, src/common/section.py:1-70, src/common/stream.py:1-50, src/vith/plan.py:1-80, src/main.py:1-60.
